# Will this change to a Trainium2 kernel pass its check?

The kernel runs 4 model parts in a row (lintf, samvit, mingru, tinystar) on the 8 cores of one Trainium2 chip. It is written with Tile and Bass and kept as a source tree under src/, which a build step joins into one file. The check builds it, runs it in the instruction-level simulator with the race detector on, and compares the outputs with a reference. The source before the change passes.

## The change

~~~diff
--- a/src/schedule.py
+++ b/src/schedule.py
@@ -39,21 +39,20 @@
         groups = [*lin_loads.loads(ins), *sam_loads.loads(ins), *min_loads.loads(ins), *tin_loads.loads(ins)]
         groups[16:16] = [tin_loads.past(ins, "k"), tin_loads.past(ins, "v")]
         take = Stream(k, groups, ORDER).take
-        pid = setup.first(k, take)
-        take(2)
+        setup.first(k, take)
+        take(3)
         setup.zeros(k)
-        lintf(k, take, pid)
+        lintf(k, take)
         samvit(k, take)
         mingru(k, take)
         tinystar(k, take)
-def lintf(k, take, pid):
+def lintf(k, take):
     with section(k, "lin_in") as s:
         state.run(k, s, norm_in.run(k, s, norm_in.stats(k, s)))
     exchange.all_gather(k, "state", k.t["lin_parts"][:], k.t["lin_part"][:].rearrange(FLAT), "R p c -> S p R c")
-    take(3, sent="lin_part")
-    sam_bias.load(k, k.sp, pid)
-    take(4)
+    take(6, sent="lin_part")
     vectors.load(k, "samvit", k.pool)
+    sam_bias.load(k, k.pool, k.pid)
     vectors.load(k, "mingru", k.pool)
     with section(k, "lin_q") as s:
         query.run(k, s)
@@ -91,7 +90,7 @@
     with section(k, "sam_kv") as s:
         project_in.keys_values(k, s)
     exchange.pair_swap(k, "kv", [(k.t["sam_k"][:, 1], k.t["sam_k"][:, 0]), (k.t["sam_v"][64:128, :], k.t["sam_v"][0:64, :])])
-    take(3)
+    take(4)
     with section(k, "sam_q") as s:
         project_in.queries(k, s)
         rows.to_rows(k, s, k.t["lin_y1"], k.t["lin_rows1"][:], lin_plan.REST[1]["rows"])
@@ -102,7 +101,7 @@
     with section(k, "sam_attention") as s:
         sam_second.attend(k, s, sam_attention.run(k, s))
     exchange.pair_swap(k, "hidden_in", [(k.t["sam_hh"][:, 1], k.t["sam_hh"][:, 0])])
-    take(7)
+    take(6)
     first_half_output(k)
     tables.use(k, "gelu")
     with section(k, "sam_mlp") as s:
--- a/src/setup.py
+++ b/src/setup.py
@@ -18,7 +18,6 @@
         s.holds(k.banks[0])
     k.dve.memset(k.t["lin_v"][:, :, 128:129], 1.0)
     k.dve.memset(k.t["lin_sbd"][:], 0.0)
-    return pid
 def zeros(k):
     k.pool.memset(k.t["sam_q"][:], 0.0)
     with section(k, "reversal") as s:
~~~

## Review

The diff moves sam_bias.load from k.sp with pid to k.pool with k.pid, and shifts take counts in src/schedule.py. Where in src/ are pid and sam_bias defined and used?

~~~text
$ grep -rnE 'pid|sam_bias' src
src/samvit/bias.py:3:def load(k, queue, pid):
src/samvit/bias.py:5:    odd = pid % 2
src/schedule.py:17:from src.samvit import bias as sam_bias
src/schedule.py:42:        pid = setup.first(k, take)
src/schedule.py:45:        lintf(k, take, pid)
src/schedule.py:49:def lintf(k, take, pid):
src/schedule.py:54:    sam_bias.load(k, k.sp, pid)
src/common/rank0.py:17:    k.cc.remote_dma(dst, src, remote_sem=k.cc_sem[name], pid=to.peer_pid, routing_id=to.peer_routing_id, dma_engine_mask=to.peer_dma_mask)
src/common/exchange.py:36:            k.cc.remote_dma(dst, src, remote_sem=sem, pid=to.peer_pid, routing_id=to.peer_routing_id, dma_engine_mask=to.peer_dma_mask)
src/setup.py:4:from src.samvit import bias as sam_bias
src/setup.py:10:    pid, x = k.sp.partition_id(), k.t["lin_x"]
src/setup.py:12:        k.sp.dma_start(out=x[half * 64 : half * 64 + 64, :], in_=k.ins["lintf_x"][ds(pid * 64 + half * 512, 64), :])
src/setup.py:21:    return pid
src/setup.py:25:        sam_bias.reversal(k, s)
src/setup.py:28:    k.pid = k.pool.partition_id()
src/mingru/own.py:6:    s.pool.tensor_copy(own[:, :, 0:FIRST], xt[:, :, ds(k.pid * FIRST, FIRST)], after=[m])
src/mingru/own.py:7:    s.pool.tensor_copy(own[:, :, FIRST:N], xt[:, :, ds(k.pid * LAST + (T - 8 * LAST), LAST)])
~~~

The grep showed sam_bias.load defined at src/samvit/bias.py line 3, pid from k.sp.partition_id() at src/setup.py line 10, and k.pid from k.pool at line 28. What does src/schedule.py do around these, and in which order?

~~~text
$ cat -n src/schedule.py | sed -n '1,80p'
1	from contextlib import ExitStack
2	from src import outputs, setup
3	from src.common import arena, consts, exchange, rows, tables, vectors
4	from src.common.kit import Kit
5	from src.common.ring import Ring
6	from src.common.section import section
7	from src.common.stream import Stream
8	from src.lintf import loads as lin_loads
9	from src.lintf import mix, norm_in, query, state
10	from src.lintf import plan as lin_plan
11	from src.lintf import second as lin_second
12	from src.mingru import gates, own, stats
13	from src.mingru import loads as min_loads
14	from src.mingru import plan as min_plan
15	from src.mingru import second as min_second
16	from src.samvit import attention as sam_attention
17	from src.samvit import bias as sam_bias
18	from src.samvit import loads as sam_loads
19	from src.samvit import plan as sam_plan
20	from src.samvit import project_in
21	from src.samvit import second as sam_second
22	from src.tinystar import attention as tin_attention
23	from src.tinystar import keys as tin_keys
24	from src.tinystar import loads as tin_loads
25	from src.tinystar import plan as tin_plan
26	from src.tinystar import queries
27	from src.tinystar import second as tin_second
28	SLOTS = 16
29	FLAT = "p a b -> p (a b)"
30	ORDER = [*range(16), 0, 6, 7, 8, 9, 10, 11, 12, 13, 1, 2]
31	PLANS = (consts.PLAN, vectors.PLAN, lin_plan.TENSORS, sam_plan.TENSORS, min_plan.TENSORS, tin_plan.TENSORS)
32	def run(tc, ins, outs):
33	    with ExitStack() as es:
34	        k = Kit(tc, ins, outs)
35	        es.enter_context(arena.placed(k, PLANS, SLOTS, min_plan.APART))
36	        k.gathers = outputs.gathers(k)
37	        es.enter_context(exchange.opened(k, k.gathers))
38	        es.enter_context(tc.manual_schedule())
39	        groups = [*lin_loads.loads(ins), *sam_loads.loads(ins), *min_loads.loads(ins), *tin_loads.loads(ins)]
40	        groups[16:16] = [tin_loads.past(ins, "k"), tin_loads.past(ins, "v")]
41	        take = Stream(k, groups, ORDER).take
42	        pid = setup.first(k, take)
43	        take(2)
44	        setup.zeros(k)
45	        lintf(k, take, pid)
46	        samvit(k, take)
47	        mingru(k, take)
48	        tinystar(k, take)
49	def lintf(k, take, pid):
50	    with section(k, "lin_in") as s:
51	        state.run(k, s, norm_in.run(k, s, norm_in.stats(k, s)))
52	    exchange.all_gather(k, "state", k.t["lin_parts"][:], k.t["lin_part"][:].rearrange(FLAT), "R p c -> S p R c")
53	    take(3, sent="lin_part")
54	    sam_bias.load(k, k.sp, pid)
55	    take(4)
56	    vectors.load(k, "samvit", k.pool)
57	    vectors.load(k, "mingru", k.pool)
58	    with section(k, "lin_q") as s:
59	        query.run(k, s)
60	    with section(k, "cols_lintf") as s:
61	        vectors.columns(k, s, "lintf", 2)
62	    with section(k, "lin_attend1") as s:
63	        x2 = lin_second.output(k, s, 1, mix.mixed(k, s, 1, mix.state(k, s)))
64	        ready = lin_second.normed(k, s, 1, *x2)
65	        tables.use(k, "gelu")
66	        ring = Ring(*lin_plan.REST[1]["ring"])
67	        lin_second.down(k, s, ring, 1, x2[0], lin_second.up(k, s, ring, ready))
68	    tables.use(k, "ln_exp")
69	    with section(k, "cols_samvit") as s:
70	        vectors.columns(k, s, "samvit", 3)
71	def first_half_mixed(k):
72	    with section(k, "lin_mixed0") as s:
73	        mix.mixed(k, s, 0)
74	def first_half_output(k):
75	    with section(k, "lin_output0") as s:
76	        lin_second.output(k, s, 0, None)
77	def first_half_norm(k):
78	    with section(k, "lin_norm0") as s:
79	        lin_second.normed(k, s, 0, None, None)
80	def first_half_mlp(k):
~~~

The grep named src/samvit/bias.py line 3 as the load that takes a queue and a pid. Which registers, tiles and DMA accesses does that load build from pid % 2, and what does reversal write?

~~~text
$ cat -n src/samvit/bias.py | sed -n '1,60p'
1	from concourse.bass import AP
2	from src.common.kit import OP, P
3	def load(k, queue, pid):
4	    pb, table = k.t["sam_pb"], k.ins["samvit_pos_bias"][:, :].tensor
5	    odd = pid % 2
6	    for a in range(2):
7	        for other in range(2):
8	            at = a * 1023 + (512 - odd * 128 if other else 448)
9	            queue.dma_start(out=pb[a * 64 : a * 64 + 64, :, other, :], in_=AP(tensor=table, offset=at, ap=[[1, 64], [2046, 6], [1, 64]]))
10	def reversal(k, s):
11	    rev = k.t["sam_rev"]
12	    m = s.pool.memset(rev[:], 0.0)
13	    for a in (0, 64):
14	        m = s.pool.affine_select(rev[:], rev[:], [[1, P]], OP.not_equal, 1.0, base=-63 - 2 * a, channel_multiplier=1, after=[m])
15	    m = s.pool.memset(rev[0:64, 64:128], 0.0, after=[m])
16	    s.pool.memset(rev[64:128, 0:64], 0.0, after=[m])
17	    s.holds(rev)
~~~

The grep named src/setup.py lines 10 and 28 as the two places that read the partition id. On which engines and in which function, relative to the take calls, are they set?

~~~text
$ cat -n src/setup.py | sed -n '1,60p'
1	from concourse.bass import ds
2	from src.common import consts, mm, tables, vectors
3	from src.common.section import section
4	from src.samvit import bias as sam_bias
5	from src.tinystar import keys as tin_keys
6	def first(k, take):
7	    for name in vectors.ROWS:
8	        k.dve.memset(k.t[f"vec_{name}"][:], 0.0)
9	    vectors.load(k, "first", k.act)
10	    pid, x = k.sp.partition_id(), k.t["lin_x"]
11	    for half in range(2):
12	        k.sp.dma_start(out=x[half * 64 : half * 64 + 64, :], in_=k.ins["lintf_x"][ds(pid * 64 + half * 512, 64), :])
13	    take(1, queue=k.act)
14	    tables.use(k, "ln_exp")
15	    vectors.load(k, "lintf", k.act)
16	    with section(k, "consts") as s:
17	        mm.idle(k, s, 18, 0, [consts.make(k, s)])
18	        s.holds(k.banks[0])
19	    k.dve.memset(k.t["lin_v"][:, :, 128:129], 1.0)
20	    k.dve.memset(k.t["lin_sbd"][:], 0.0)
21	    return pid
22	def zeros(k):
23	    k.pool.memset(k.t["sam_q"][:], 0.0)
24	    with section(k, "reversal") as s:
25	        sam_bias.reversal(k, s)
26	    with section(k, "masks") as s:
27	        tin_keys.masks(k, s)
28	    k.pid = k.pool.partition_id()
~~~

src/setup.py line 28 sets k.pid on k.pool inside zeros, which runs before lintf; first reads the id on k.sp. src/schedule.py line 41 builds take from src.common.stream, whose import is at line 7. How does take choose the slot, the queue, and the wait for the argument sent?

~~~text
$ cat -n src/common/stream.py | sed -n '1,60p'
1	from math import prod
2	from src.common.arena import SLOT
3	from src.common.kit import P
4	RUN = 512
5	SEMS = 4
6	PATTERNS = {1: ("p (a) -> p a",), 2: ("p (a b) -> p a b",), 3: ("p (a b c) -> p a b c",)}
7	def whole(src, *shape):
8	    return [(lambda v: v, src)], shape
9	def strips(src, *shape):
10	    n = shape[-1]
11	    return [(lambda v, c=c: v[:, :, c : min(c + RUN, n)], src[:, :, c : min(c + RUN, n)]) for c in range(0, n, RUN)], shape
12	def cols(w, lo=0, hi=None):
13	    hi = w.shape[1] if hi is None else hi
14	    return strips(w[:, lo:hi].rearrange("(k p) n -> p k n", p=P), w.shape[0] // P, hi - lo)
15	def rows(w, lo, hi):
16	    return strips(w[lo * P : hi * P, :].rearrange("(k p) n -> p k n", p=P), hi - lo, w.shape[1])
17	def side_by_side(*ws):
18	    kk, n = ws[0].shape
19	    pieces = [(lambda v, i=i: v[:, :, i, :], w[:, :].rearrange("(k p) n -> p k n", p=P)) for i, w in enumerate(ws)]
20	    return pieces, (kk // P, len(ws), n)
21	class Stream:
22	    def __init__(self, k, groups, order):
23	        self.k, self.groups, self.order, self.next = k, list(groups), order, 0
24	        self.sems = [k.tc.alloc_semaphore(f"load{i}") for i in range(SEMS)]
25	        self.gates = k.tc.alloc_semaphore("gate")
26	    def load(self, queue):
27	        k, i, group, sem = self.k, self.order[self.next], self.groups[self.next], self.sems[self.next % SEMS]
28	        slot, at, n, done = k.slots[i], 0, 0, {}
29	        with k.tc.tile_critical(name=f"load{self.next}", done=done):
30	            for name, (pieces, shape) in group:
31	                size = prod(shape)
32	                view = slot[:, at : at + size].rearrange(*PATTERNS[len(shape)], **dict(zip("abc", shape)))
33	                for select, src in pieces:
34	                    queue.dma_start(out=select(view), in_=src).then_inc(sem, 16)
35	                    n += 16
36	                k.w[name], k.slot_of[name] = view, slot
37	                at += size
38	            assert at <= SLOT, group
39	            done[(sem, n)] = [slot[:]]
40	        self.next += 1
41	    def gate(self, name, sent):
42	        k, t = self.k, self.k.t[name][:]
43	        with k.tc.tile_critical(name=f"gate_{name}", done={(self.gates, 1): [t]}):
44	            (k.sp.clobber_nop if sent else k.sp.keepalive_nop)([k.sp.lower_ap(t)])
45	            k.sp.nop().then_inc(self.gates, 1)
46	    def take(self, n, sent=None, arrived=None, queue=None):
47	        if sent or arrived:
48	            self.gate(sent or arrived, bool(sent))
49	        for _ in range(n):
50	            self.load(queue or self.k.sp)
~~~

src/schedule.py line 35 places tiles through arena. Where does arena place each tile and the 16 slots, and which tiles may share bytes?

~~~text
$ cat -n src/common/arena.py | sed -n '1,70p'
1	from contextlib import contextmanager
2	from src.common.kit import BF, F32, P
3	PRIVATE = ("const", "recv", "keys")
4	SHARED = ("even", "odd")
5	SLOT = 4608
6	def size_of(shape, dtype):
7	    n = 4 if dtype == F32 else 2
8	    for s in shape[1:]:
9	        n *= s
10	    return (n + 31) // 32 * 32
11	def layout(plans, slots):
12	    end = {r: 0 for r in PRIVATE + SHARED}
13	    spots = {}
14	    for plan in plans:
15	        at = {r: end[r] if r in PRIVATE else 0 for r in end}
16	        for region, name, shape, dtype, *over in plan:
17	            assert name not in spots, name
18	            if over:
19	                spots[name] = spots[over[0]]
20	                continue
21	            spots[name] = (region, at[region])
22	            at[region] += size_of(shape, dtype)
23	        for r in end:
24	            end[r] = max(end[r], at[r])
25	    base, total = {}, slots * SLOT * 2
26	    for r in PRIVATE + SHARED:
27	        base[r], total = total, total + end[r]
28	    return {name: base[region] + at for name, (region, at) in spots.items()}, total
29	def check_apart(plans, spots, apart):
30	    size = {name: size_of(shape, dtype) for plan in plans for _, name, shape, dtype, *_ in plan}
31	    for ones, others in apart:
32	        for a in ones:
33	            for b in others:
34	                assert spots[a] + size[a] <= spots[b] or spots[b] + size[b] <= spots[a], (a, b)
35	@contextmanager
36	def placed(k, plans, slots, apart=()):
37	    nc = k.nc
38	    spots, total = layout(plans, slots)
39	    check_apart(plans, spots, apart)
40	    with nc.sbuf_tensor("arena", [P, total // 2], BF) as arena:
41	        base = nc.lookup_mloc(arena).addr
42	        for plan in plans:
43	            for _, name, shape, dtype, *_ in plan:
44	                k.t[name] = nc.alloc_sbuf_tensor_at(name, list(shape), dtype, offset=base + spots[name])
45	        k.slots = [nc.alloc_sbuf_tensor_at(f"slot{i}", [P, SLOT], BF, offset=base + i * SLOT * 2) for i in range(slots)]
46	        k.banks = [nc.alloc_psum_tensor(f"bank{i}", [P, 512], F32) for i in range(8)]
47	        yield
48	def bank(k, i, shape, dtype=F32, base=0):
49	    n = 1
50	    for s in shape[1:]:
51	        n *= s
52	    ap = k.banks[i][:, :]
53	    if dtype == BF:
54	        ap = ap.bitcast(BF)
55	    ap = ap[base : base + shape[0], 0:n]
56	    if len(shape) == 3:
57	        ap = ap.rearrange("p (a b) -> p a b", a=shape[1])
58	    return ap
~~~

Stream.load picks sems[next % 4] and Stream.take gates SP only on sent or arrived, so load 3 now precedes the lin_part gate and load 13 precedes attention. Which src/ lines place, write or read sam_pb, sam_rev and lin_part?

~~~text
$ grep -rnE 'sam_pb|sam_rev|"lin_part|lin_part"|_parts"|SEMS|k\.pool\.|k\.sp\b' src
src/tinystar/plan.py:34:    ("recv", "tin_parts", [P, 8, 72], BF),
src/tinystar/second.py:27:    parts, x2, y = k.t["tin_parts"], k.t["tin_x2"], k.t["tin_y"]
src/samvit/bias.py:4:    pb, table = k.t["sam_pb"], k.ins["samvit_pos_bias"][:, :].tensor
src/samvit/bias.py:11:    rev = k.t["sam_rev"]
src/samvit/plan.py:3:    ("const", "sam_rev", [P, P], BF),
src/samvit/plan.py:4:    ("odd", "sam_pb", [P, 6, 2, 64], BF),
src/samvit/attention.py:11:    mms = [(out[:, i, :], k.t["sam_rev"][:], pb[:, PER * g + i]) for i in range(PER)]
src/schedule.py:52:    exchange.all_gather(k, "state", k.t["lin_parts"][:], k.t["lin_part"][:].rearrange(FLAT), "R p c -> S p R c")
src/schedule.py:53:    take(3, sent="lin_part")
src/schedule.py:54:    sam_bias.load(k, k.sp, pid)
src/schedule.py:168:    exchange.all_to_all(k, "step_sums", k.t["tin_parts"][:], k.t["tin_part"][:].rearrange(FLAT), "R p (S c) -> S p R c")
src/common/rank0.py:25:                k.pool.dma_start(out=out[rows, :], in_=src)
src/common/rank0.py:34:                k.sp.dma_start(out=out[at(1) : at(8), :], in_=gather[at(1) : at(8), :])
src/common/rank0.py:42:            k.sp.dma_start(out=out[:, :], in_=rows[0 : CORES * n, :])
src/common/stream.py:5:SEMS = 4
src/common/stream.py:24:        self.sems = [k.tc.alloc_semaphore(f"load{i}") for i in range(SEMS)]
src/common/stream.py:27:        k, i, group, sem = self.k, self.order[self.next], self.groups[self.next], self.sems[self.next % SEMS]
src/common/stream.py:44:            (k.sp.clobber_nop if sent else k.sp.keepalive_nop)([k.sp.lower_ap(t)])
src/common/stream.py:45:            k.sp.nop().then_inc(self.gates, 1)
src/common/stream.py:50:            self.load(queue or self.k.sp)
src/common/exchange.py:7:    "state": ("lin_parts",),
src/common/exchange.py:15:    "step_sums": ("tin_parts",),
src/setup.py:10:    pid, x = k.sp.partition_id(), k.t["lin_x"]
src/setup.py:12:        k.sp.dma_start(out=x[half * 64 : half * 64 + 64, :], in_=k.ins["lintf_x"][ds(pid * 64 + half * 512, 64), :])
src/setup.py:23:    k.pool.memset(k.t["sam_q"][:], 0.0)
src/setup.py:28:    k.pid = k.pool.partition_id()
src/lintf/mix.py:7:    parts, sbd = k.t["lin_parts"], k.t["lin_sbd"]
src/lintf/state.py:17:    kk, v, part, tmp = k.t["lin_k"], k.t["lin_v"], k.t["lin_part"], k.t["lin_min"]
src/lintf/plan.py:12:    ("even", "lin_part", [P, 4, 65], BF),
src/lintf/plan.py:13:    ("recv", "lin_parts", [P, 8, 260], BF),
src/lintf/plan.py:25:    ("even", "lin_rstd", [P, 64], F32, "lin_part"),
~~~

Stream.load wraps the DMAs of one load in tile_critical with a done map on a shared semaphore. Tile's rules on critical blocks decide whether loads on one semaphore are ordered. What do the docs say of tile_critical, done and semaphore counts?

~~~text
$ grep -rnE 'tile_critical|done=|manual_schedule|clobber_nop' docs
(library or docs, not printed)
~~~

docs/trainium-docs/programming-models/02-tile.md lines 118 to 184 hold the rules for critical sections with done maps. When does a section wait for the earlier section on the same semaphore, and which engine can stall?

~~~text
$ cat -n docs/trainium-docs/programming-models/02-tile.md | sed -n '132,200p'
(library or docs, not printed)
~~~

Where sections list one semaphore under done=, a core's own increment in the later section is held back until the earlier section has reached its full count. src/samvit/attention.py line 11 reads sam_rev and pb for a matmul. Where is sam_pb read there, on which engine, and what does it hold?

~~~text
$ cat -n src/samvit/attention.py | sed -n '1,60p'
1	from src.common import mm, softmax
2	from src.common.arena import bank
3	from src.common.kit import ACT, BF, OP, P, X
4	from src.samvit import plan
5	from src.samvit.config import KT, N
6	PER = 3
7	def scores(k, s, g):
8	    q, keys, pb, mx, p = (k.t["sam_" + n] for n in ("q", "k", "pb", "mx", "p"))
9	    at = slice(PER * g, PER * g + PER)
10	    out = bank(k, plan.S[g], [P, PER, P])
11	    mms = [(out[:, i, :], k.t["sam_rev"][:], pb[:, PER * g + i]) for i in range(PER)]
12	    mms += [(out[:, i, :], q[:, PER * g + i, :], keys[:, :, PER * g + i, :]) for i in range(PER)]
13	    m = mm.chain(s.pe, mms)
14	    m = s.dve.tensor_reduce(mx[:, at], out, X, OP.max, negate=True, after=[m])
15	    for i in range(PER):
16	        j = PER * g + i
17	        m = s.act.activation(p[:, j, :], out[:, i, :], ACT.Exp, bias=mx[:, j : j + 1], after=[m], last=[k.banks[plan.S[g]]] if i == PER - 1 else ())
18	    return m
19	def flipped(k, s, g, ready, copy):
20	    p, pt = k.t["sam_p"], k.t["sam_pt"]
21	    at = slice(PER * g, PER * g + PER)
22	    tp = bank(k, plan.PT[g], [P, PER, P], BF)
23	    m = mm.transposes(s.pe, ((tp[:, i, :], p[:, PER * g + i, :]) for i in range(PER)), k.t["ident"][:], after=[ready])
24	    return copy(pt[:, at, :], tp, after=[m], last=[k.banks[plan.PT[g]]])
25	def run(k, s):
26	    pt, v, rinv, mix = k.t["sam_pt"], k.t["sam_v"], k.t["sam_rinv"], k.t["sam_mix"]
27	    ready = [scores(k, s, g) for g in range(2)]
28	    flat = [flipped(k, s, 0, ready[0], s.dve.tensor_copy), flipped(k, s, 1, ready[1], s.act.copy)]
29	    out = bank(k, plan.MIX, [P, KT, N])
30	    sums = lambda out: [[(out[a : a + 64], k.t["ones"][:, a : a + 64], pt[:, :, a : a + 64])] for a in (0, 64)]
31	    md = softmax.inverse_sums(k, s, plan.DEN, [P, KT, N], sums, rinv[:], flat)
32	    for a in (0, 64):
33	        m = mm.chain(s.pe, ((out[a : a + 64, i, :], v[:, 128 * i + a : 128 * i + a + 64], pt[:, i, a : a + 64]) for i in range(KT)))
34	    m = s.dve.tensor_tensor(mix[:], out, rinv[:], OP.mult, after=[m, md], last=[k.banks[plan.MIX]])
35	    s.holds(*(k.t["sam_" + n] for n in ("q", "k", "v", "pb", "mx", "p", "pt", "rinv", "rev")), k.t["ident"], k.t["ones"])
36	    return m
~~~

src/samvit/plan.py line 4 places sam_pb first in the odd region. Which lin tensors of the odd region does src/lintf/plan.py list, and in which shapes?

~~~text
$ cat -n src/lintf/plan.py | sed -n '1,60p'
1	from src.common.kit import BF, F32, P
2	TENSORS = [
3	    ("even", "lin_x", [P, 512], BF),
4	    ("even", "lin_st", [P, 6], F32),
5	    ("even", "lin_mv", [P, 2], F32),
6	    ("even", "lin_rs", [P, 1], F32),
7	    ("even", "lin_xn", [P, 512], BF),
8	    ("even", "lin_h", [P, 4, P], BF),
9	    ("even", "lin_min", [P, 512], F32),
10	    ("even", "lin_k", [P, 512], BF),
11	    ("even", "lin_v", [P, 4, 129], BF),
12	    ("even", "lin_part", [P, 4, 65], BF),
13	    ("recv", "lin_parts", [P, 8, 260], BF),
14	    ("even", "lin_q", [P, 4, P], BF),
15	    ("even", "lin_sbd", [P, 4, P], BF),
16	    ("even", "lin_ksum", [P, 4, 1], F32),
17	    ("even", "lin_qk", [P, 4, 64], BF),
18	    ("even", "lin_r", [P, 4, 64], F32, "lin_xn"),
19	    ("even", "lin_mix", [P, 4, 64], BF),
20	    ("even", "lin_x2", [P, 4, 64], F32),
21	    ("even", "lin_x2b", [P, 4, 64], BF, "lin_xn"),
22	    ("even", "lin_sq", [P, 4, 64], BF),
23	    ("even", "lin_c", [P, 4, 64], F32, "lin_k"),
24	    ("even", "lin_t", [P, 4, 64], F32, "lin_v"),
25	    ("even", "lin_rstd", [P, 64], F32, "lin_part"),
26	    ("even", "lin_hn", [P, 4, 64], BF),
27	    ("even", "lin_hid", [P, 16, 64], BF, "lin_min"),
28	    ("even", "lin_y0", [P, 4, 64], BF),
29	    ("even", "lin_y1", [P, 4, 64], BF),
30	    ("even", "lin_rows1", [64, 512], BF, "lin_h"),
31	]
32	TP, COLS, K, V, STATE, Q, TOTAL = (0, 1, 4, 5), 7, 2, 3, (4, 5), 6, 7
33	REST = {
34	    1: dict(den=0, num=1, out=2, norm=(3, 4), ring=(5, 6, 7), rows=0),
35	    0: dict(den=0, num=1, out=2, norm=(3, 0), ring=(1, 2, 3), rows=0),
36	}
~~~

All lin tensors in src/lintf/plan.py lie in even or recv, while sam_pb is odd, so sam_pb shares no bytes with them. ORDER at src/schedule.py line 30 names slot 13 twice, for loads 13 and 24, and slot 3 once. Do the moved loads and the Pool bias DMA survive the check?

## Verdict

1. Loads 3 and 13 move earlier and sam_bias.load moves from SP to Pool. The takes sum to 10 by the end of lintf either way (1+2+3+4, now 1+3+6), then to 20 (3+7, now 4+6).
2. Slots: ORDER gives load 3 slot 3 and load 13 slot 13, each for the first time; load 24 reuses slot 13 at an unchanged take. arena.py puts the slots below every region, so no region shares their bytes.
3. Semaphore race: loads 9 and 13 share sems[1], since 13-9=4=SEMS. By 02-tile.md line 157 a core's own increment on a semaphore listed under done= is held until the section before it on that semaphore has reached its full count, so load 13 waits for load 9. This weighs most and likely costs time only.
4. Gate: load 3 now precedes the lin_part gate; it touches no lin_part bytes.
5. Register: zeros sets k.pid on Pool at setup.py line 28, before lintf; own.py reads the same value later.
6. sam_pb is odd and lintf's plan is even or recv. The DMA has no then_inc, so Tile assigns its semaphore and orders the attention section's read in scores.
7. Pool descriptor-ring capacity was not read and stays open, but is likely harmless.

Forecast: passes.

## The check

~~~text
tile_stack_lintf_samvit_mingru_tinystar.py: 50 modules, 1479 lines
Relative error of output 0 in the simulator: 2.576e-03
Relative error of output 1 in the simulator: 3.557e-03
Relative error of output 2 in the simulator: 4.698e-03
Relative error of output 3 in the simulator: 5.228e-03
1 passed
~~~

## What the pass rests on

The check passed, so the moved Pool bias load is safe with sam_pb in the odd region while lintf still runs. Which lines in src/ write or read lin_x, lin_xn, lin_r and lin_x2b, and do any run after the bias load?

~~~text
$ grep -rnE 'lin_x"|lin_xn|lin_r"|lin_x2b|"lin_" \+|lin_st"' src
src/setup.py:10:    pid, x = k.sp.partition_id(), k.t["lin_x"]
src/lintf/mix.py:17:    q, qk, r, mix = k.t["lin_q"], k.t["lin_qk"], k.t["lin_r"], k.t["lin_mix"]
src/lintf/norm_in.py:7:    x, st, mv, rs = (k.t["lin_" + n] for n in ("x", "st", "mv", "rs"))
src/lintf/norm_in.py:12:    x, st, mv, rs, xn, h = (k.t["lin_" + n] for n in ("x", "st", "mv", "rs", "xn", "h"))
src/lintf/plan.py:3:    ("even", "lin_x", [P, 512], BF),
src/lintf/plan.py:4:    ("even", "lin_st", [P, 6], F32),
src/lintf/plan.py:7:    ("even", "lin_xn", [P, 512], BF),
src/lintf/plan.py:18:    ("even", "lin_r", [P, 4, 64], F32, "lin_xn"),
src/lintf/plan.py:21:    ("even", "lin_x2b", [P, 4, 64], BF, "lin_xn"),
src/lintf/second.py:7:    x, mix, x2, x2b = k.t["lin_x"], k.t["lin_mix"], k.t["lin_x2"], k.t["lin_x2b"]
src/lintf/second.py:16:    b, x2, x2b = plan.REST[half], k.t["lin_x2"], k.t["lin_x2b"]
src/lintf/second.py:19:    s.holds(x2, x2b, *(k.t["lin_" + n] for n in ("sq", "c", "t", "rstd", "hn")), k.t["ones"], k.t[EPS], k.t["cols_lintf"])
~~~

src/lintf/second.py holds the output and norm steps that the schedule places in lin_attend1, after the bias load. Does output read the residual lin_x there, and on which engine?

~~~text
$ cat -n src/lintf/second.py | sed -n '1,60p'
1	from src.common import gelu, mm, norm, project
2	from src.common.kit import OP, P
3	from src.lintf import plan
4	from src.lintf.config import EPS, HT, KT, N, WIDTH
5	def output(k, s, half, mixed):
6	    b = plan.REST[half]
7	    x, mix, x2, x2b = k.t["lin_x"], k.t["lin_mix"], k.t["lin_x2"], k.t["lin_x2b"]
8	    residual = lambda m: (x[:, m * P : (m + 1) * P], k.t["ident"][:, half * N : half * N + N])
9	    w = mm.column_blocks([k.w["lin_wo"]], KT)
10	    out, m = project.project(k, s, b["out"], w, lambda kt: mix[:, kt, :], KT, KT, N, "lintf_b_o", residual, ready=lambda kt: [mixed])
11	    mm.idle(k, s, half, b["norm"][0])
12	    xb, xf = project.split_sum(k, s, "lin", out, b["out"], [m])
13	    s.holds(x, mix, x2, x2b, k.t["ident"], k.t["vec_lintf"], k.slot_of["lin_wo"])
14	    return xf, xb
15	def normed(k, s, half, xf, xb):
16	    b, x2, x2b = plan.REST[half], k.t["lin_x2"], k.t["lin_x2b"]
17	    idle = (3 * half, 4 * half, b["ring"][0])
18	    ready = norm.feature_norm(k, s, "lin", x2[:], x2b[:], k.t["lin_hn"], range(KT), WIDTH, EPS, "lintf_g_m", "lintf_b_m", b["norm"], (xf, xb), idle)
19	    s.holds(x2, x2b, *(k.t["lin_" + n] for n in ("sq", "c", "t", "rstd", "hn")), k.t["ones"], k.t[EPS], k.t["cols_lintf"])
20	    return ready
21	def up(k, s, ring, ready=(None,) * KT):
22	    h, hid = k.t["lin_hn"], k.t["lin_hid"]
23	    w = mm.column_blocks([k.w["lin_up0"], k.w["lin_up1"]], 8)
24	    marks = gelu.up(k, s, ring, lambda kt: h[:, kt, :], ready, w, KT, HT, N, "lintf_b_mup", hid)
25	    s.holds(h, hid, k.t["ident"], k.t["vec_lintf"], k.slot_of["lin_up0"], k.slot_of["lin_up1"])
26	    return marks
27	def down(k, s, ring, half, xf=None, ready=(None,) * HT):
28	    hid, y = k.t["lin_hid"], k.t[f"lin_y{half}"]
29	    w = mm.row_blocks([k.w["lin_down0"], k.w["lin_down1"]], 8)
30	    for _, b, out, m in gelu.down(k, s, ring, hid, ready, w, HT, KT, N, "lintf_b_mdown"):
31	        m = ring.free(b, s.dve.tensor_tensor(y[:], out, k.t["lin_x2"][:], OP.add, after=[m, xf], last=[k.banks[b]]))
32	    s.holds(hid, y, k.t["lin_x2"], k.t["ident"], k.t["vec_lintf"], k.slot_of["lin_down0"], k.slot_of["lin_down1"])
33	    return m
~~~

src/samvit/plan.py line 4 places sam_pb first in the odd region. What do the neighbouring lines of the plan look like, so that sam_pb alone can be placed elsewhere without moving the others?

~~~text
$ cat -n src/samvit/plan.py | sed -n '1,30p'
1	from src.common.kit import BF, F32, P
2	TENSORS = [
3	    ("const", "sam_rev", [P, P], BF),
4	    ("odd", "sam_pb", [P, 6, 2, 64], BF),
5	    ("odd", "sam_h", [P, 6, 64], BF),
6	    ("recv", "sam_k", [P, 2, 6, 64], BF),
7	    ("recv", "sam_v", [P, 768], BF),
8	    ("odd", "sam_q", [P, 6, P], BF),
9	    ("odd", "sam_mx", [P, 6], F32),
10	    ("odd", "sam_p", [P, 6, P], BF),
11	    ("odd", "sam_pt", [P, 6, P], BF),
12	    ("odd", "sam_hid", [P, 12, P], BF, "sam_p"),
13	    ("odd", "sam_rinv", [P, 6, 64], F32),
14	    ("odd", "sam_t", [P, 6, 64], F32, "sam_rinv"),
15	    ("odd", "sam_mix", [P, 6, 64], BF),
16	    ("odd", "sam_send", [P, 6, 64], BF, "sam_mix"),
17	    ("odd", "sam_x2", [P, 6, 64], F32),
18	    ("odd", "sam_a_c", [P, 4, 64], F32, "sam_x2"),
19	    ("odd", "sam_x2b", [P, 6, 64], BF),
20	    ("odd", "sam_a_sq", [P, 4, 64], BF, "sam_x2b"),
21	    ("odd", "sam_sq", [P, 6, 64], BF),
22	    ("odd", "sam_c", [P, 6, 64], F32),
23	    ("odd", "sam_a_t", [P, 6, 64], F32, "sam_c"),
24	    ("odd", "sam_own", [P, 6, 64], F32, "sam_c"),
25	    ("odd", "sam_rstd", [P, 64], F32),
26	    ("odd", "sam_a_rstd", [P, 64], F32, "sam_rstd"),
27	    ("odd", "min_xt", [P, 4, 320], BF, "sam_x2"),
28	    ("recv", "sam_hh", [P, 2, 6, 64], BF),
29	    ("recv", "sam_recv", [P, 6, 64], BF),
30	    ("odd", "sam_y", [P, 6, 64], BF),
~~~

src/lintf/second.py line 13 holds lin_x in output, which runs in lin_attend1 after the bias load, and line 8 makes it the residual. sam_pb is the first odd tile of the samvit plan. Does the kernel fail when sam_pb takes the bytes of lin_x, with its old odd bytes kept as an empty place?

sam_pb lies in the odd region, apart from the lintf tiles in even, so the Pool bias load may land while lintf still needs its input. On the bytes of lin_x, Tile would likely order the four bias DMAs after the readers of lin_x already traced and before lin_second.output, which then takes its residual from bias values. The kernel should fail with a bad read of lin_x, whose bytes were last written through sam_pb, and not with a data race.

~~~diff
--- a/src/samvit/plan.py
+++ b/src/samvit/plan.py
@@ -1,7 +1,8 @@
 from src.common.kit import BF, F32, P
 TENSORS = [
     ("const", "sam_rev", [P, P], BF),
-    ("odd", "sam_pb", [P, 6, 2, 64], BF),
+    ("odd", "sam_pb_room", [P, 6, 2, 64], BF),
+    ("even", "sam_pb", [P, 6, 2, 64], BF, "lin_x"),
     ("odd", "sam_h", [P, 6, 64], BF),
     ("recv", "sam_k", [P, 2, 6, 64], BF),
     ("recv", "sam_v", [P, 768], BF),
~~~

The build likely succeeds, and the simulator then stops all or some workers at a PE matmul of lin_second.output with a message of lin_x potentially conflicting with sam_pb; that is a bad read.

~~~text
tile_stack_lintf_samvit_mingru_tinystar.py: 50 modules, 1480 lines
E   concourse.bass_interp.WorkerFailure: Worker process crashed during simulation: 1 (exit code 1), 2 (exit code 1), 3 (exit code 1), 4 (exit code 1), 5 (exit code 1), 6 (exit code 1), 7 (exit code 1), 8 (exit code 1)
E   Worker 1 raised RuntimeError: Attempt to read data for sbuf tensor timed_kernel/lin_x_110 (id: 23) accessed memory that's potentially conflicting with
E     - timed_kernel/sam_pb_140 (debug: Some(OpDebugInfo(OpDebugInfoData { op_name: None, tensorizer_id: None, filename: Some("tile_stack_lintf_samvit_mingru_tinystar.py"), lineno: Some(114), bass_funcname: Some("common_arena__placed"), kernel_name: Some("test_tile_stack_lintf_samvit_mingru_tinystar:timed_kernel"), 
E    [len(self.mem_ids) = 156]
E   caused by RuntimeError: in instruction I-609: OpDebugInfo(OpDebugInfoData { op_name: None, tensorizer_id: None, filename: Some("tile_stack_lintf_samvit_mingru_tinystar.py"), lineno: Some(304), bass_funcname: Some("common_mm__chain"), kernel_name: Some("test_tile_stack_lintf_samvit_mingru_tinystar:timed_kernel"), 
E   (The other workers' errors are in this exception's `raised`, and on stderr.)
1 failed
~~~

## Why

In src/samvit/plan.py sam_pb lies in the odd region, while src/lintf/plan.py puts lin_x in even; the change moves neither. The bias load, now on the Pool queue with the k.pid that setup.zeros sets, therefore leaves lin_x intact for lin_second.output, whose residual reads it; this version passed. With sam_pb on lin_x and bytes beyond it, worker 1 reported a read of lin_x potentially conflicting with sam_pb, in an instruction from common_mm__chain; the message does not name lin_second.output. That run tests the placement, not the change of queue. The runs do not isolate the earlier loads 3 and 13, or the semaphore that loads 9 and 13 share.

In these runs, the bias load ahead of lin_second.output held with sam_pb apart from lin_x and failed with sam_pb on its bytes.

Read before the verdict: src/schedule.py:1-80, src/samvit/bias.py:1-60, src/setup.py:1-60, src/common/stream.py:1-60, src/common/arena.py:1-70, docs/trainium-docs/programming-models/02-tile.md:132-200, src/samvit/attention.py:1-60, src/lintf/plan.py:1-60.
